# Will this change to a Trainium2 kernel pass its check?

The kernel runs 3 model parts in a row (unet, mamba780, pythia1b) on the 8 cores of one Trainium2 chip. It is written with Tile and Bass and kept as a source tree under src/, which a build step joins into one file. The check builds it, runs it in the instruction-level simulator with the race detector on, and compares the outputs with a reference. The source before the change passes.

## The change

~~~diff
--- a/src/common/consts.py
+++ b/src/common/consts.py
@@ -7,12 +7,13 @@
     ("qsel", "const", 1056, (128, 32), BF),
     ("epsc", "const", 1120, (128, 2), F32),
     ("mhalf", "const", 1152, (128, 1), F32),
-    ("spare", "const", 1216, (128, 1), F32),
+    ("spare", "const", 1216, (128, 4), F32),
     ("negmask", "const", 1376, (128, 128), BF),
     ("sel", "const", 1632, (96, 6, 128), BF),
     ("nsel", "const", 3168, (96, 6), BF),
     ("pswap", "const", 3200, (128, 128), F32),
-    ("dtap", "const", 5184, (128, 5, 4, 128), BF),
+    ("dtap", "const", 5184, (128, 3, 4, 128), BF),
+    ("btap", "const", 8256, (128, 4, 32), BF),
     ("rsel", "const", 1184, (10, 3), BF),
     ("ga", "late", 10752, (128, 128), F32),
     ("gb", "late", 11264, (128, 128), F32),
@@ -70,4 +71,5 @@
         g.memset(t[64:65, :], 1.0)
     g.memset(s.vaug[:, :, :, 64:65], 1.0)
     g.memset(s.vrow_p[:], 0.0)
+    g.memset(s.vrow_t[:, 384:512], 0.0)
 
--- a/src/common/kit.py
+++ b/src/common/kit.py
@@ -20,6 +20,8 @@
     def own(self, ap, n):
         cut = bass.ds(self.pid * n, n)
         return ap[cut] if ap.ndim == 1 else ap[:, cut]
+    def low(self):
+        return bass.ds(self.nc.s_assert_within(self.pid * 32 + 3072, 3072, 3296), 32)
     def own_row(self):
         return bass.ds(self.pid, 1)
     def shared(self, ap):
--- a/src/common/tables.py
+++ b/src/common/tables.py
@@ -1,3 +1,3 @@
-def ahead(k, function):
-    return k.nc.scalar.activation(k.s.spare[:], k.s.mhalf[:], function)
+def ahead(k, function, n=0):
+    return k.nc.scalar.activation(k.s.spare[:, n : n + 1], k.s.mhalf[:], function)
 
--- a/src/common/vectors.py
+++ b/src/common/vectors.py
@@ -8,9 +8,9 @@
     ("gamf", "const", 4480, (128, 12), F32),
     ("skipv", "const", 4544, (128, 3), F32),
     ("dtc", "const", 4576, (96, 5), F32),
-    ("vm", "const", 4608, (128, 23), F32),
+    ("vm", "const", 4608, (128, 19), F32),
     ("vp", "const", 4704, (128, 80), F32),
-    ("vrow_t", "w_pythia", 36864, (4, 640), BF),
+    ("vrow_t", "w_pythia", 36864, (4, 512), BF),
     ("vrow_p", "w_pythia", 38144, (80, 128), BF),
     ("vrow_g", "w_pythia", 38400, (3, 128), BF),
     ("vrow_h", "w_pythia", 38656, (6, 128), BF),
@@ -20,7 +20,7 @@
 ]
 UNET = ("g_r1", "b_r1", "b_c1c", "time", "g_r2", "b_r2", "b_c2c", "g_at", "b_at", "b_o")
 HEAD = dict(bq_own=0, bk_own=1, bv_own=2, bq_sh=3, bk_sh=4, bv_sh=5)
-G_O = 20
+G_O = 16
 COLS = dict(g_a=(0, 16), b_a=(16, 16), g_m=(32, 16), b_m=(48, 16), b_q=(64, 2), b_k=(66, 2), b_v=(68, 2), b_up=(70, 8), cos=(78, 1), sin=(79, 1))
 def head(s, name):
     return s.vu[:, HEAD[name] : HEAD[name] + 1]
@@ -45,17 +45,17 @@
 def mamba(k):
     s, i = k.s, k.i
     taps, g = i["mamba780_taps"][:, :], i["mamba780_g_a"]
-    return [(3, s.vrow_t, [(s.vrow_t[:, 0:384], k.own(taps, 384)), (s.vrow_t[:, 384:640], taps[:, 3072:3328])]),
+    return [(3, s.vrow_t, [(s.vrow_t[:, 0:384], k.own(taps, 384)), (s.vrow_t[:, 480:512], taps[:, k.low()])]),
             (4, s.vrow_g, [(s.vrow_g[:], i["mamba780_g_o"][:].rearrange("(r c) -> r c", c=128))]),
             (5, s.dtsrc, [(s.dtsrc[n : n + 1, :], i["mamba780_" + name][:].unsqueeze(0)) for n, name in enumerate(("dt_bias", "a_log", "skip"))]),
             (6, s.gam, [(s.gam[:, 0:10], g[0:1280].rearrange("(p c) -> p c", c=10)), (s.gam[:, 10:12], g[1280:1536].rearrange("(p c) -> p c", c=2))])]
 def turn_mamba(k):
     nc, s = k.nc, k.s
     t = nc.tensor
-    for n in range(5):
+    for n in range(4):
         t.matmul(k.bank(6, 128, 4, 4 * n), lhsT=s.vrow_t[:, 128 * n : 128 * n + 128], rhs=s.ident[0:4, 0:4], start=True, stop=True)
     t.matmul(k.bank(6, 128, 3, G_O), lhsT=s.vrow_g[:], rhs=s.ident[0:3, 0:3], start=True, stop=True)
-    nc.vector.tensor_copy(s.vm[:], k.bank(6, 128, 23))
+    nc.vector.tensor_copy(s.vm[:], k.bank(6, 128, 19))
     nc.vector.tensor_copy(s.gamf[:], s.gam[:])
     nc.vector.tensor_copy(s.dtrow[:].rearrange("r (a b) -> r a b", a=3)[:, :, 0:6], s.dtsrc[:].unsqueeze(1).broadcast_to([3, 3, 6]))
     t.matmul(k.bank(6, 96, 3, 32), lhsT=s.dtrow[:], rhs=s.ident[0:3, 0:3], start=True, stop=True)
--- a/src/loads.py
+++ b/src/loads.py
@@ -31,7 +31,9 @@
 def qkv(k):
     s, i = k.s, k.i
     u, half = i["mamba780_w_u"], [(0, 5), (5, 10)]
-    return 2, repeated(s.wdt, i["mamba780_w_dt"][:, :], [(0, 10)]) + repeated(s.wu, k.own(u[:, :], 384), half) + repeated(s.wbc, u[:, 3072:3328], half)
+    low = u[:, k.low()]
+    return 2, (repeated(s.wdt, i["mamba780_w_dt"][:, :], [(0, 10)]) + repeated(s.wu, k.own(u[:, :], 384), half)
+               + [(s.wdb, s.wdb[:, 0:10, 96:128], rows(low[0:1280], 10)), (s.wdb, s.wdb[:, 10:12, 96:128], rows(low[1280:1536], 2))])
 def scores(k):
     s, i = k.s, k.i
     return 10, repeated(s.wz, i["mamba780_w_z"][:, :], [(0, 5), (5, 10)])
--- a/src/mamba/gates.py
+++ b/src/mamba/gates.py
@@ -13,9 +13,10 @@
         nc.scalar.activation(s.gate[:, n, :], s.wtmp[:], FN.Silu).then_inc(k.act, 1)
 def grams(k):
     nc, s = k.nc, k.s
-    with k.tc.tile_critical(name="mamba_grams", done={(k.pe, 1): [s.act5[:]], (k.act, 1): [s.gt[:], *k.whole(0)]}):
+    with k.tc.tile_critical(name="mamba_grams", done={(k.pe, 1): [s.bcall[:]], (k.act, 1): [s.gt[:], *k.whole(0)]}):
         for b, at, n in PAIRS:
-            m = nc.tensor.matmul(k.bank(0, 128, n, at), lhsT=s.act5[:, 3, 128 * b : 128 * b + 128], rhs=s.act5[:, 4, T - n : T], start=True, stop=True)
+            for q in range(4):
+                m = nc.tensor.matmul(k.bank(0, 128, n, at), lhsT=s.bcall[:, q, 128 * b : 128 * b + 128], rhs=s.bcall[:, 4 + q, T - n : T], start=q == 0, stop=q == 3)
         m.then_inc(k.pe, 1)
         nc.scalar.wait_ge(k.pe, 1)
         nc.scalar.copy(s.gt[:], k.bank(0, 128, 768)).then_inc(k.act, 1)
--- a/src/mamba/intake.py
+++ b/src/mamba/intake.py
@@ -8,6 +8,7 @@
     g.memset(s.sel5[:], 0.0)
     g.affine_select(out=s.sel5[:], in_=s.sel5[:], compare_op=OP.not_equal, fill=1.0, base=0, pattern=[[-1, 5], [1, 128]], channel_multiplier=-5)
     g.memset(s.u[:, :, UH - 3 : UH], 0.0)
+    g.memset(s.ub[:, UH - 3 : UH], 0.0)
     g.memset(s.ones96[:], 1.0)
 def local_moves(k):
     nc, s = k.nc, k.s
--- a/src/mamba/plan.py
+++ b/src/mamba/plan.py
@@ -3,16 +3,16 @@
     ("wz", "w_mamba", 0, (128, 12, 384), BF),
     ("wmo", "w_mamba", 9216, (128, 24, 192), BF),
     ("wu", "w_mamba", 18432, (128, 12, 384), BF),
-    ("wbc", "w_mamba", 27648, (128, 12, 256), BF),
-    ("wdt", "w_mamba", 33792, (128, 12, 6), BF),
-    ("wdt96", "w_mamba", 33952, (128, 12, 96), BF),
+    ("wdt", "w_mamba", 33024, (128, 12, 6), BF),
+    ("wdb", "w_mamba", 33184, (128, 12, 128), BF),
     *[(f"xf{n}", "late", 2560 + 1536 * n, (128, 2, 384), BF) for n in range(5)],
     ("mgall0", "late", 0, (128, 8, 384), BF),
     ("mgall1", "late", 6144, (128, 8, 384), BF),
     ("mgall2", "w_mamba", 0, (128, 8, 384), BF),
     ("xg", "act", 0, (128, 12, 384), BF),
     ("sel5", "w_unet", 15616, (26, 5, 128), BF),
-    ("act5", "act", 10752, (128, 5, 384), BF),
+    ("act3", "act", 10752, (128, 3, 384), BF),
+    ("bcall", "w_unet", 4096, (32, 8, 384), BF),
     ("gate", "act", 14592, (128, 3, 384), BF),
     ("rbc", "act", 16896, (128, 384), F32),
     ("parts", "act", 18432, (96, 384), BF),
@@ -21,7 +21,9 @@
     *[(f"mloc{n}", "act", 23040 + 768 * n, (128, 384), BF) for n in range(3)],
     ("xres", "act", 25344, (128, 3, 192), BF),
     *[(f"y1_{n}", "act", 26496 + 384 * n, (128, 192), BF) for n in range(3)],
-    ("u", "act", 27648, (128, 5, 400), BF),
+    ("u", "act", 27648, (128, 3, 400), BF),
+    ("ub", "act", 30048, (128, 400), BF),
+    ("bcl", "act", 30848, (32, 384), BF),
     ("sq", "act", 31648, (128, 4, 384), BF),
     ("dtv", "act", 34720, (96, 384), F32),
     ("run", "act", 36256, (96, 384), F32),
--- a/src/mamba/project.py
+++ b/src/mamba/project.py
@@ -1,30 +1,27 @@
-from src.common import stream
+from src.common import exchange, stream
 from src.common.tables import ahead
 from src.common.types import FN, OP
 from src.mamba import intake, steps
 from src.mamba.config import CHUNKS, CUT, ORDER, T, TAIL, UH
-BANK = (4, 5, 0, 1, 4)
-CONV = (2, 7, 6, 2, 7)
-READY = (13, 14, 18, 20, 23)
-SCALED = (15, 16, 17, 18, 26)
-DONE = (21, 22, 24, 25, 27)
-CONV_FREE = (0, 0, 0, 15, 16)
+BANK = (4, 5, 0)
+CONV = (2, 7, 3)
+READY = (13, 14, 18)
+SCALED = (16, 17, 18)
+DONE = (21, 22, 24)
+LOW = slice(96, 128)
 def taps(k):
-    for t in range(5):
+    s, v = k.s, k.nc.vector
+    for t in range(3):
         for j in range(4):
-            k.nc.vector.tensor_scalar(k.s.dtap[:, t, j, :], k.s.ident[:], k.s.vm[:, 4 * t + j : 4 * t + j + 1], None, OP.mult)
+            v.tensor_scalar(s.dtap[:, t, j, :], s.ident[:], s.vm[:, 4 * t + j : 4 * t + j + 1], None, OP.mult)
+    for j in range(4):
+        v.tensor_scalar(s.btap[LOW, j, :], s.ident[LOW, 96:128], s.vm[LOW, 12 + j : 13 + j], None, OP.mult)
 def tensor_engine(k):
     s, t = k.s, k.nc.tensor
     def tile(n, c, i):
-        w, at = (s.wu, 128 * n) if n < 3 else (s.wbc, 128 * (n - 3))
-        return t.matmul(k.bank(BANK[n], 128, T), lhsT=w[:, c, at : at + 128], rhs=s.xg[:, c, :], start=i == 0, stop=i == CHUNKS - 1)
-    def whole(n):
-        for i, c in enumerate(ORDER):
-            m = tile(n, c, i)
-        m.then_inc(k.pe, 1)
+        return t.matmul(k.bank(BANK[n], 128, T), lhsT=s.wu[:, c, 128 * n : 128 * n + 128], rhs=s.xg[:, c, :], start=i == 0, stop=i == CHUNKS - 1)
     def conv(n):
         t.wait_ge(k.dve, SCALED[n])
-        t.wait_ge(k.act, CONV_FREE[n])
         for j in range(4):
             m = t.matmul(k.bank(CONV[n], 128, T), lhsT=s.dtap[:, n, j, :], rhs=s.u[:, n, UH - 3 + j : UH - 3 + j + T], start=j == 0, stop=j == 3)
         m.then_inc(k.pe, 1)
@@ -32,7 +29,7 @@
         if i == 10:
             intake.repeat(k)
         t.wait_ge(k.dve, i + 1)
-        last = [tile(0, c, i), tile(1, c, i), t.matmul(k.bank(6, 96, T), lhsT=s.wdt96[:, c, :], rhs=s.xg[:, c, :], start=i == 0, stop=i == CHUNKS - 1)]
+        last = [tile(0, c, i), tile(1, c, i), t.matmul(k.bank(6, 128, T), lhsT=s.wdb[:, c, :], rhs=s.xg[:, c, :], start=i == 0, stop=i == CHUNKS - 1)]
         if i == CHUNKS - 1:
             for m in last:
                 m.then_inc(k.pe, 1)
@@ -40,61 +37,66 @@
             intake.summed(k, i - 1)
     intake.summed(k, CHUNKS - 1)
     t.wait_ge(k.act, 12)
-    whole(2)
+    for i, c in enumerate(ORDER):
+        m = tile(2, c, i)
+    m.then_inc(k.pe, 1)
     intake.spread(k)
-    whole(3)
-    conv(0), conv(1)
-    t.wait_ge(k.dve, SCALED[0])
-    whole(4)
-    conv(2), conv(3)
-    t.wait_ge(k.dve, SCALED[1])
+    t.wait_ge(k.dve, 14)
+    for j in range(4):
+        m = t.matmul(k.bank(1, 32, T), lhsT=s.btap[LOW, j, :], rhs=s.ub[LOW, UH - 3 + j : UH - 3 + j + T], start=j == 0, stop=j == 3)
+    m.then_inc(k.pe, 1)
+    conv(0)
+    t.wait_ge(k.dve, 13)
+    conv(1)
     for n in range(3):
         for i, c in enumerate(ORDER):
             m = t.matmul(k.bank(5, 128, TAIL, TAIL * n), lhsT=s.wz[:, c, 128 * n : 128 * n + 128], rhs=s.xg[:, c, CUT:T], start=i == 0, stop=i == CHUNKS - 1)
     m.then_inc(k.pe, 1)
-    conv(4)
+    t.wait_ge(k.act, 13)
+    conv(2)
 def vector_engine(k):
     s, v = k.s, k.nc.vector
-    def scaled(n):
-        v.wait_ge(k.pe, READY[n])
-        v.tensor_mul(s.u[:, n, UH : UH + T], k.bank(BANK[n], 128, T), s.rbc[:]).then_inc(k.dve, 1)
     intake.gains(k)
     intake.root(k, pe=17, dve=12)
     v.wait_ge(k.act, 13)
+    v.tensor_mul(s.ub[LOW, UH : UH + T], k.bank(6, 128, T)[LOW], s.rbc[LOW]).then_inc(k.dve, 1)
     v.tensor_mul(s.rem[:], k.bank(6, 96, T), s.rbc[0:96]).then_inc(k.dve, 1)
-    for n in range(4):
-        scaled(n)
+    for n in range(3):
+        v.wait_ge(k.pe, READY[n])
+        v.tensor_mul(s.u[:, n, UH : UH + T], k.bank(BANK[n], 128, T), s.rbc[:]).then_inc(k.dve, 1)
     steps.running_sum(k, act=14, dve=18)
-    scaled(4)
-    v.wait_ge(k.pe, 26)
+    v.wait_ge(k.pe, 23)
     v.tensor_tensor(s.gate24[:], k.bank(5, 128, 3 * TAIL).rearrange("p (n t) -> p n t", n=3), s.rbc[:, CUT:T].unsqueeze(1).broadcast_to([128, 3, TAIL]), OP.mult).then_inc(k.dve, 1)
 def scalar_engine(k):
     s, a = k.s, k.nc.scalar
     def silu(n):
         a.wait_ge(k.pe, DONE[n])
-        a.activation(s.act5[:, n, :], k.bank(CONV[n], 128, T), FN.Silu).then_inc(k.act, 1)
+        a.activation(s.act3[:, n, :], k.bank(CONV[n], 128, T), FN.Silu).then_inc(k.act, 1)
     ahead(k, FN.Softplus)
     intake.squares(k)
     a.wait_ge(k.pe, 19)
     a.copy(s.rbc[:], k.bank(3, 128, T)).then_inc(k.act, 1)
-    steps.positive(k, dve=14)
-    ahead(k, FN.Silu)
-    for n in range(4):
-        silu(n)
-    a.wait_ge(k.dve, 27)
+    steps.positive(k, dve=15)
+    ahead(k, FN.Silu, 1)
+    a.wait_ge(k.pe, 20)
+    a.activation(s.bcl[:], k.bank(1, 32, T), FN.Silu).then_inc(k.act, 1)
+    silu(0), silu(1)
+    a.wait_ge(k.dve, 26)
     a.activation(s.gate24[:], s.gate24[:], FN.Silu).then_inc(k.act, 1)
-    silu(4)
-    ahead(k, FN.Exp).then_inc(k.act, 1)
+    silu(2)
+    ahead(k, FN.Exp, 2).then_inc(k.act, 1)
 def project(k, loads):
     s = k.s
-    x = [getattr(s, f"xf{n}")[:] for n in range(5)] + [s.sel5[:]]
-    done = {(k.pe, 27): [*x, s.wu[:], s.wbc[:], s.wz[:], s.wdt96[:], s.dtap[:], s.ones[:], s.identf[:], s.u[:], s.sq[:], s.rt[:], s.xg[:], *k.whole(*range(8))],
-            (k.act, 21): [s.spare[:], s.mhalf[:], *x[:5], s.act5[:], s.gate24[:], s.dtv[:], s.sq[:], s.rbc[:], s.dtc[:], *k.whole(0, 2, 6, 7)],
-            (k.dve, 27): [*x[:5], s.xg[:], s.gamf[:], s.u[:], s.rem[:], s.run[:], s.parts[:], s.hi[:], s.rt[:], s.rbc[:], s.gate24[:], s.ones96[:], s.dtc[:], *k.whole(0, 4, 5, 6, 7)],
-            (k.pool, 1): [s.rt[:], s.mhalf[:]]}
-    with k.tc.tile_critical(name="mamba_project", done=done):
-        stream.issue(k, done, loads, [(k.dve, 10)])
-        tensor_engine(k)
-        vector_engine(k)
-        scalar_engine(k)
+    x = [getattr(s, f"xf{n}")[:] for n in range(5)]
+    with exchange.opened(k, [s.bcall[:]], 1) as cc:
+        done = {(k.pe, 24): [*x, s.sel5[:], s.wu[:], s.wz[:], s.wdb[:], s.dtap[:], s.btap[:], s.ones[:], s.identf[:], s.u[:], s.ub[:], s.sq[:], s.rt[:], s.xg[:], *k.whole(*range(8))],
+                (k.act, 15): [s.bcl[:]], (k.act, 20): [*x, s.spare[:], s.act3[:], s.gate24[:], s.dtv[:], s.sq[:], s.rbc[:], s.dtc[:], s.mhalf[:], *k.whole(0, 2, 7)],
+                (k.dve, 26): [*x, s.xg[:], s.gamf[:], s.u[:], s.ub[:], s.rem[:], s.run[:], s.parts[:], s.hi[:], s.rt[:], s.rbc[:], s.gate24[:], s.ones96[:], s.dtc[:], *k.whole(0, 4, 5, 6, 7)],
+                (k.pool, 1): [s.rt[:], s.mhalf[:]]}
+        with k.tc.tile_critical(name="mamba_project", done=done):
+            stream.issue(k, done, loads, [(k.dve, 10)])
+            tensor_engine(k)
+            vector_engine(k)
+            scalar_engine(k)
+        exchange.gather(k, cc, [(s.bcall[:], s.bcl[:], "R p f -> S p R f", None)])
 
--- a/src/mamba/ssd.py
+++ b/src/mamba/ssd.py
@@ -52,7 +52,7 @@
         v.wait_ge(k.pe, Y[2 * n + 1])
         if n:
             v.wait_ge(k.act, SQ[n - 1])
-        v.scalar_tensor_tensor(s.wtmp[:], s.act5[:, n, :], s.skipv[:, n : n + 1], k.bank(4 + n % 2, 128, T), OP.mult, OP.add).then_inc(k.dve, 1)
+        v.scalar_tensor_tensor(s.wtmp[:], s.act3[:, n, :], s.skipv[:, n : n + 1], k.bank(4 + n % 2, 128, T), OP.mult, OP.add).then_inc(k.dve, 1)
         v.wait_ge(k.dve, W[n])
         v.tensor_mul(s.wtmp[:], s.wtmp[:], s.gate[:, n, :]).then_inc(k.dve, 1)
         v.wait_ge(k.dve, W[n] + 1)
@@ -67,7 +67,7 @@
     with exchange.opened(k, [d[:] for d in dst], 4) as cc:
         inner = [s.dx[:], s.mm[:], s.wtmp[:], s.msq[:]]
         done = {(k.pe, 15): [*inner, s.sel[:], s.nsel[:], s.parts[:], s.ident[:], s.negmask[:], s.vdt[:], s.ones[:]], (k.act, 9): [*inner, *k.whole(0, 2)],
-                (k.dve, 16): [*inner, s.gt[:], s.act5[:], s.skipv[:], s.gate[:], s.vm[:], s.ssrow[:], *k.whole(4, 5, 6)]}
+                (k.dve, 16): [*inner, s.gt[:], s.act3[:], s.skipv[:], s.gate[:], s.vm[:], s.ssrow[:], *k.whole(4, 5, 6)]}
         for n in range(3):
             done[(k.dve, W[n] + 2)] = [src[n][:]]
         with k.tc.tile_critical(name="mamba_mix", done=done):
--- a/src/mamba/steps.py
+++ b/src/mamba/steps.py
@@ -2,9 +2,9 @@
 from src.mamba.config import T
 def prepare(k):
     nc, s = k.nc, k.s
-    nc.gpsimd.memset(s.wdt96[:], 0.0)
+    nc.gpsimd.memset(s.wdb[:, :, 0:96], 0.0)
     for part in range(3):
-        nc.gpsimd.tensor_copy(s.wdt96[:, :, 32 * part : 32 * part + 6], s.wdt[:])
+        nc.gpsimd.tensor_copy(s.wdb[:, :, 32 * part : 32 * part + 6], s.wdt[:])
     nc.scalar.activation(s.dtc[:, 3:4], s.dtc[:, 1:2], FN.Exp)
     nc.vector.tensor_scalar(s.dtc[:, 4:5], s.dtc[:, 3:4], -1.0, None, OP.mult)
 def positive(k, dve):
--- a/src/mamba/tail.py
+++ b/src/mamba/tail.py
@@ -6,8 +6,8 @@
 def tail(k, loads):
     nc, s = k.nc, k.s
     t, v, a = nc.tensor, nc.vector, nc.scalar
-    every = [s.parts[:], s.pexp[:], s.act5[:], s.vdt[:], s.dtt[:], s.g24[:], s.ex24[:], s.m24[:], s.q24[:], s.ones[:], s.ident[:]]
-    done = {(k.pe, 8): [*every, s.nsel[:], s.negmask[:], s.dtv[:], s.identf[:], *k.whole(0, 2, 4, 5, 6)], (k.act, 1): [s.ex24[:], *k.whole(4)],
+    every = [s.parts[:], s.pexp[:], s.act3[:], s.vdt[:], s.dtt[:], s.g24[:], s.ex24[:], s.m24[:], s.q24[:], s.ones[:], s.ident[:]]
+    done = {(k.pe, 8): [*every, s.bcall[:], s.nsel[:], s.negmask[:], s.dtv[:], s.identf[:], *k.whole(0, 2, 4, 5, 6)], (k.act, 1): [s.ex24[:], *k.whole(4)],
             (k.dve, 11): [s.mg24[:]], (k.dve, 13): [*every, s.sel[:], s.w24[:], s.gate24[:], s.skipv[:], s.vm[:], s.ss24[:], *k.whole(0, 2, 5, 6)]}
     with k.tc.tile_critical(name="mamba_tail", done=done):
         stream.issue(k, done, loads)
@@ -21,11 +21,12 @@
             m = t.matmul(k.bank(6, 128, HEADS, 8 * b), lhsT=s.dtv[0:HEADS, 128 * b : 128 * b + 128], rhs=s.identf[0:HEADS, 0:HEADS], start=True, stop=True)
         m.then_inc(k.pe, 1)
         for b in range(3):
-            m = t.matmul(k.bank(3, 128, TAIL, TAIL * b), lhsT=s.act5[:, 3, 128 * b : 128 * b + 128], rhs=s.act5[:, 4, CUT:T], start=True, stop=True)
+            for q in range(4):
+                m = t.matmul(k.bank(3, 128, TAIL, TAIL * b), lhsT=s.bcall[:, q, 128 * b : 128 * b + 128], rhs=s.bcall[:, 4 + q, CUT:T], start=q == 0, stop=q == 3)
         m.then_inc(k.pe, 1)
         for b in range(3):
             for n in range(3):
-                m = t.matmul(k.bank(b, 128, 128, 128 * n), lhsT=s.act5[:, n, 128 * b : 128 * b + 128], rhs=s.ident[:], start=True, stop=True)
+                m = t.matmul(k.bank(b, 128, 128, 128 * n), lhsT=s.act3[:, n, 128 * b : 128 * b + 128], rhs=s.ident[:], start=True, stop=True)
             m.then_inc(k.pe, 1)
         t.wait_ge(k.dve, 8)
         for h in range(HEADS):
@@ -48,7 +49,7 @@
             v.wait_ge(k.pe, 4 + b)
             v.tensor_tensor(s.vdt[:, b, :].rearrange("p (h e) -> p h e", h=HEADS), k.bank(b, 128, T).rearrange("p (h e) -> p h e", h=HEADS),
                             s.dtt[:, b, :].unsqueeze(2).broadcast_to([128, HEADS, 64]), OP.mult).then_inc(k.dve, 1)
-        v.tensor_tensor(s.w24[:], s.act5[:, 0:3, CUT:T], s.skipv[:].unsqueeze(2).broadcast_to([128, 3, TAIL]), OP.mult).then_inc(k.dve, 1)
+        v.tensor_tensor(s.w24[:], s.act3[:, :, CUT:T], s.skipv[:].unsqueeze(2).broadcast_to([128, 3, TAIL]), OP.mult).then_inc(k.dve, 1)
         v.wait_ge(k.act, 1)
         v.wait_ge(k.dve, 3)
         v.tensor_tensor(s.m24[:], s.ex24[:], s.g24[:].unsqueeze(2).broadcast_to([128, 3, HEADS, TAIL]), OP.mult).then_inc(k.dve, 1)
--- a/src/pythia/plan.py
+++ b/src/pythia/plan.py
@@ -12,8 +12,8 @@
     ("yg", "const", 5184, (24, 2048), BF),
     ("lst", "const", 9280, (24, 4, 6), F32),
     ("lmv", "const", 9376, (24, 4), F32),
-    ("hwa", "w_mamba", 33792, (128, 16, 24), F32),
-    ("ha", "w_mamba", 35328, (128, 16, 24), BF),
+    ("hwa", "w_mamba", 33184, (128, 16, 24), F32),
+    ("ha", "w_mamba", 34720, (128, 16, 24), BF),
     ("hwm", "w_unet", 32768, (128, 16, 24), F32),
     ("pn", "act", 36288, (24, 1536), BF),
     ("hm", "act", 39360, (128, 16, 24), BF),
~~~

## Review

No result stands before this one. The change shrinks B/C projections to 32 columns per core, gathers them with a collective, and moves tiles. Which files make up src/, and where do the mamba, exchange and memory modules lie?

~~~text
$ wc -l src/*
    1 src/NAME
  206 src/build.py
   33 src/common/arena.py
   72 src/common/consts.py
   25 src/common/exchange.py
   41 src/common/groupnorm.py
   27 src/common/kit.py
   28 src/common/stream.py
    2 src/common/tables.py
    8 src/common/types.py
   77 src/common/vectors.py
    6 src/common/warm.py
   45 src/loads.py
   27 src/main.py
   11 src/mamba/config.py
   21 src/mamba/gates.py
   51 src/mamba/intake.py
   45 src/mamba/output.py
   54 src/mamba/plan.py
   99 src/mamba/project.py
   77 src/mamba/ssd.py
   27 src/mamba/steps.py
   64 src/mamba/tail.py
   19 src/pythia/cache.py
    8 src/pythia/config.py
   96 src/pythia/heads.py
   51 src/pythia/intake.py
   35 src/pythia/output.py
   42 src/pythia/plan.py
   51 src/schedule.py
  105 src/unet/attention.py
    5 src/unet/config.py
   75 src/unet/conv.py
   42 src/unet/intake.py
   45 src/unet/plan.py
   53 src/unet/proj.py
   35 src/unet/qkv.py
 1709 total
~~~

The listing shows 37 files, 1709 lines. The order of phases decides which tiles are live together. In what order does src/schedule.py call the phases, and where do mamba project, gates and unet fall?

~~~text
$ cat -n src/schedule.py | sed -n '1,51p'
1	from src import loads
2	from src.common import consts, stream, vectors
3	from src.mamba import gates, intake as m_in, output as m_out, project as m_pr, ssd, steps, tail as m_tail
4	from src.pythia import cache, heads, intake as p_in, output as p_out
5	from src.unet import attention as u_at, conv, intake as u_in, proj, qkv as u_qkv
6	def run(k):
7	    with k.tc.manual_schedule():
8	        unet(k)
9	        mamba(k)
10	        pythia(k)
11	def unet(k):
12	    stream.start(k, loads.start(k), vectors.residues(k), loads.first(k))
13	    consts.first(k)
14	    consts.second(k)
15	    k.read_index()
16	    stream.vectors(k, "unet_biases", vectors.heads(k), loads.second(k))
17	    u_in.intake(k)
18	    conv.first(k, loads.conv0(k), consts.third)
19	    stream.vectors(k, "mamba_vectors", vectors.mamba(k))
20	    vectors.turn_heads(k)
21	    conv.second(k, loads.conv1(k))
22	    stream.vectors(k, "pythia_vectors", vectors.pythia(k))
23	    u_qkv.project(k, loads.qkv(k))
24	    u_at.attend(k, loads.scores(k), loads.keys(k))
25	    vectors.turn_mamba(k)
26	    steps.prepare(k)
27	    vectors.turn_pythia(k)
28	    m_in.prepare(k)
29	    proj.output(k)
30	    m_pr.taps(k)
31	    cache.turn_keys(k, 0, 6, (6, 7))
32	def mamba(k):
33	    proj.send_rows(k)
34	    m_pr.project(k, loads.project(k))
35	    m_in.local_moves(k)
36	    m_tail.tail(k, loads.tail(k))
37	    gates.gate(k, 0)
38	    m_out.tail(k)
39	    p_in.receive(k)
40	    cache.turn_keys(k, 6, 12, (6, 7))
41	    gates.gate(k, 1)
42	    gates.gate(k, 2)
43	    gates.grams(k)
44	def pythia(k):
45	    p_in.norm(k, loads.norm(k))
46	    ssd.mix(k)
47	    heads.heads(k)
48	    p_in.residual(k)
49	    m_out.everything(k)
50	    p_out.down(k)
51	    p_out.finish(k)
~~~

The listing named src/common/exchange.py at 25 lines without its contents. What does exchange.opened allocate, what does gather do with the rearrange string and the last argument, and on which queue does it run?

~~~text
$ cat -n src/common/exchange.py | sed -n '1,25p'
1	from contextlib import contextmanager
2	from src.common.types import GROUP
3	LOCAL = 3
4	@contextmanager
5	def opened(k, outs, pieces):
6	    with k.tc.collective(replica_groups=GROUP, shared_outs=outs, sems=pieces + LOCAL) as cc:
7	        yield cc
8	def exchange(k, cc, moves, form):
9	    left, incs = k.nc.gpsimd.remote_dma_broadcast_local_sem_inc, []
10	    for n, (out, in_, pattern, sizes) in enumerate(moves):
11	        mine = cc.sems[n % LOCAL - LOCAL]
12	        if n >= LOCAL:
13	            cc.wait_inc(mine, left, acquire_for_writing=[moves[n - LOCAL][1]], block_collective=True)
14	        incs.append(cc.remote_dma_broadcast_einops(out, in_, remote_sem=cc.sems[n], sizes=sizes, local_sem=mine, **{form: pattern}))
15	    for n in range(max(0, len(moves) - LOCAL), len(moves)):
16	        cc.wait_inc(cc.sems[n % LOCAL - LOCAL], left, acquire_for_writing=[moves[n][1]], block_collective=True)
17	    for n, inc in enumerate(incs):
18	        cc.wait_inc(cc.sems[n], inc, acquire=[moves[n][0]])
19	def gather(k, cc, moves):
20	    exchange(k, cc, moves, "repeat")
21	def scatter(k, cc, moves):
22	    exchange(k, cc, moves, "rearrange")
23	def channels(pieces, a, b, cols):
24	    rows = [a[32 * r : 32 * r + 32, 0:cols] for r in range(4)] + [b[:, 0:cols]]
25	    return [(pieces[r][:, :, 0:cols], rows[r], "R (p c) f -> S (R p) c f", dict(c=2, p=16)) for r in range(5)]
~~~

The listing named src/mamba/plan.py at 54 lines without its contents. Which tiles lie in the act, w_mamba and late regions, and do ub, bcl, wdb and the shrunken u overlap any of them?

~~~text
$ cat -n src/mamba/plan.py | sed -n '1,54p'
1	from src.common.types import BF, F32
2	TENSORS = [
3	    ("wz", "w_mamba", 0, (128, 12, 384), BF),
4	    ("wmo", "w_mamba", 9216, (128, 24, 192), BF),
5	    ("wu", "w_mamba", 18432, (128, 12, 384), BF),
6	    ("wbc", "w_mamba", 27648, (128, 12, 256), BF),
7	    ("wdt", "w_mamba", 33792, (128, 12, 6), BF),
8	    ("wdt96", "w_mamba", 33952, (128, 12, 96), BF),
9	    *[(f"xf{n}", "late", 2560 + 1536 * n, (128, 2, 384), BF) for n in range(5)],
10	    ("mgall0", "late", 0, (128, 8, 384), BF),
11	    ("mgall1", "late", 6144, (128, 8, 384), BF),
12	    ("mgall2", "w_mamba", 0, (128, 8, 384), BF),
13	    ("xg", "act", 0, (128, 12, 384), BF),
14	    ("sel5", "w_unet", 15616, (26, 5, 128), BF),
15	    ("act5", "act", 10752, (128, 5, 384), BF),
16	    ("gate", "act", 14592, (128, 3, 384), BF),
17	    ("rbc", "act", 16896, (128, 384), F32),
18	    ("parts", "act", 18432, (96, 384), BF),
19	    ("vdt", "act", 19200, (128, 3, 384), BF),
20	    ("gt", "act", 21504, (128, 768), BF),
21	    *[(f"mloc{n}", "act", 23040 + 768 * n, (128, 384), BF) for n in range(3)],
22	    ("xres", "act", 25344, (128, 3, 192), BF),
23	    *[(f"y1_{n}", "act", 26496 + 384 * n, (128, 192), BF) for n in range(3)],
24	    ("u", "act", 27648, (128, 5, 400), BF),
25	    ("sq", "act", 31648, (128, 4, 384), BF),
26	    ("dtv", "act", 34720, (96, 384), F32),
27	    ("run", "act", 36256, (96, 384), F32),
28	    ("rem", "act", 37792, (96, 384), F32),
29	    ("hi", "act", 39328, (96, 384), BF),
30	    ("rt", "act", 40096, (128, 8), F32),
31	    ("dtt", "act", 40128, (128, 3, 6), F32),
32	    ("pexp", "act", 40224, (96, 6, 24), BF),
33	    ("gate24", "act", 40512, (128, 3, 24), F32),
34	    ("xres24", "late", 10240, (24, 192), BF),
35	    ("ones96", "late", 10624, (96, 384), F32),
36	    ("g24", "act", 27648, (128, 3, 24), BF),
37	    ("ex24", "act", 27808, (128, 3, 6, 24), BF),
38	    ("m24", "act", 28672, (128, 3, 6, 24), BF),
39	    ("w24", "act", 29536, (128, 3, 24), F32),
40	    ("q24", "act", 29824, (128, 3, 24), BF),
41	    ("mg24", "act", 29984, (128, 3, 24), BF),
42	    ("ss24", "act", 30144, (1, 24), F32),
43	    ("mg24all", "act", 30240, (128, 8, 72), BF),
44	    ("ss24all", "act", 31392, (8, 24), F32),
45	    ("y1t", "act", 31488, (24, 192), BF),
46	    ("r24", "act", 31872, (24, 2), F32),
47	    ("dx", "act", 27648, (128, 2, 768), BF),
48	    ("mm", "act", 30720, (128, 2, 768), BF),
49	    ("wtmp", "act", 33792, (128, 384), F32),
50	    ("msq", "act", 35328, (128, 384), BF),
51	    ("ssrow", "act", 36096, (128, 9), F32),
52	    ("ssall", "const", 9504, (128, 8, 9), F32),
53	    ("r2", "act", 36160, (128, 6), F32),
54	]
~~~

The listing named src/mamba/project.py at 99 lines without its contents. What semaphore counts does each engine reach in the unchanged phase, and which lines does the change leave in place?

~~~text
$ cat -n src/mamba/project.py | sed -n '1,80p'
1	from src.common import stream
2	from src.common.tables import ahead
3	from src.common.types import FN, OP
4	from src.mamba import intake, steps
5	from src.mamba.config import CHUNKS, CUT, ORDER, T, TAIL, UH
6	BANK = (4, 5, 0, 1, 4)
7	CONV = (2, 7, 6, 2, 7)
8	READY = (13, 14, 18, 20, 23)
9	SCALED = (15, 16, 17, 18, 26)
10	DONE = (21, 22, 24, 25, 27)
11	CONV_FREE = (0, 0, 0, 15, 16)
12	def taps(k):
13	    for t in range(5):
14	        for j in range(4):
15	            k.nc.vector.tensor_scalar(k.s.dtap[:, t, j, :], k.s.ident[:], k.s.vm[:, 4 * t + j : 4 * t + j + 1], None, OP.mult)
16	def tensor_engine(k):
17	    s, t = k.s, k.nc.tensor
18	    def tile(n, c, i):
19	        w, at = (s.wu, 128 * n) if n < 3 else (s.wbc, 128 * (n - 3))
20	        return t.matmul(k.bank(BANK[n], 128, T), lhsT=w[:, c, at : at + 128], rhs=s.xg[:, c, :], start=i == 0, stop=i == CHUNKS - 1)
21	    def whole(n):
22	        for i, c in enumerate(ORDER):
23	            m = tile(n, c, i)
24	        m.then_inc(k.pe, 1)
25	    def conv(n):
26	        t.wait_ge(k.dve, SCALED[n])
27	        t.wait_ge(k.act, CONV_FREE[n])
28	        for j in range(4):
29	            m = t.matmul(k.bank(CONV[n], 128, T), lhsT=s.dtap[:, n, j, :], rhs=s.u[:, n, UH - 3 + j : UH - 3 + j + T], start=j == 0, stop=j == 3)
30	        m.then_inc(k.pe, 1)
31	    for i, c in enumerate(ORDER):
32	        if i == 10:
33	            intake.repeat(k)
34	        t.wait_ge(k.dve, i + 1)
35	        last = [tile(0, c, i), tile(1, c, i), t.matmul(k.bank(6, 96, T), lhsT=s.wdt96[:, c, :], rhs=s.xg[:, c, :], start=i == 0, stop=i == CHUNKS - 1)]
36	        if i == CHUNKS - 1:
37	            for m in last:
38	                m.then_inc(k.pe, 1)
39	        if i:
40	            intake.summed(k, i - 1)
41	    intake.summed(k, CHUNKS - 1)
42	    t.wait_ge(k.act, 12)
43	    whole(2)
44	    intake.spread(k)
45	    whole(3)
46	    conv(0), conv(1)
47	    t.wait_ge(k.dve, SCALED[0])
48	    whole(4)
49	    conv(2), conv(3)
50	    t.wait_ge(k.dve, SCALED[1])
51	    for n in range(3):
52	        for i, c in enumerate(ORDER):
53	            m = t.matmul(k.bank(5, 128, TAIL, TAIL * n), lhsT=s.wz[:, c, 128 * n : 128 * n + 128], rhs=s.xg[:, c, CUT:T], start=i == 0, stop=i == CHUNKS - 1)
54	    m.then_inc(k.pe, 1)
55	    conv(4)
56	def vector_engine(k):
57	    s, v = k.s, k.nc.vector
58	    def scaled(n):
59	        v.wait_ge(k.pe, READY[n])
60	        v.tensor_mul(s.u[:, n, UH : UH + T], k.bank(BANK[n], 128, T), s.rbc[:]).then_inc(k.dve, 1)
61	    intake.gains(k)
62	    intake.root(k, pe=17, dve=12)
63	    v.wait_ge(k.act, 13)
64	    v.tensor_mul(s.rem[:], k.bank(6, 96, T), s.rbc[0:96]).then_inc(k.dve, 1)
65	    for n in range(4):
66	        scaled(n)
67	    steps.running_sum(k, act=14, dve=18)
68	    scaled(4)
69	    v.wait_ge(k.pe, 26)
70	    v.tensor_tensor(s.gate24[:], k.bank(5, 128, 3 * TAIL).rearrange("p (n t) -> p n t", n=3), s.rbc[:, CUT:T].unsqueeze(1).broadcast_to([128, 3, TAIL]), OP.mult).then_inc(k.dve, 1)
71	def scalar_engine(k):
72	    s, a = k.s, k.nc.scalar
73	    def silu(n):
74	        a.wait_ge(k.pe, DONE[n])
75	        a.activation(s.act5[:, n, :], k.bank(CONV[n], 128, T), FN.Silu).then_inc(k.act, 1)
76	    ahead(k, FN.Softplus)
77	    intake.squares(k)
78	    a.wait_ge(k.pe, 19)
79	    a.copy(s.rbc[:], k.bank(3, 128, T)).then_inc(k.act, 1)
80	    steps.positive(k, dve=14)
~~~

project.py printed up to line 80 and gave counts, banks and waits; exchange.py shows gpsimd waits per piece. Hazards named: bcall in w_unet, bcl against tail tiles, banks 1 and 3, counts. Who lies in w_unet?

~~~text
$ grep -rnE '"w_unet"' src
src/mamba/plan.py:14:    ("sel5", "w_unet", 15616, (26, 5, 128), BF),
src/pythia/plan.py:3:    ("pdown", "w_unet", 0, (128, 8, 2048), BF),
src/pythia/plan.py:8:    ("kn", "w_unet", 18432, (128, 24, 256), BF),
src/pythia/plan.py:17:    ("hwm", "w_unet", 32768, (128, 16, 24), F32),
src/common/arena.py:5:    "w_unet": (0, 34560),
src/unet/plan.py:3:    ("wc1", "w_unet", 0, (128, 3, 10, 160), BF),
src/unet/plan.py:4:    ("wc2", "w_unet", 9600, (128, 3, 10, 160), BF),
src/unet/plan.py:5:    ("wqkv", "w_unet", 19200, (128, 10, 576), BF),
src/unet/plan.py:6:    ("wo0", "w_unet", 30720, (64, 8, 160), BF),
src/unet/plan.py:8:    ("wos", "w_unet", 33280, (64, 4, 160), BF),
src/unet/plan.py:11:    ("mix0_all", "w_unet", 4096, (64, 8, 512), BF),
src/unet/plan.py:34:    ("y0b", "w_unet", 12288, (32, 512), BF),
src/unet/plan.py:35:    ("y0tok", "w_unet", 13312, (128, 4, 160), BF),
src/unet/plan.py:36:    ("y0a", "w_unet", 14592, (128, 512), BF),
src/unet/plan.py:39:    ("mixtok0", "w_unet", 0, (128, 4, 64), BF),
src/unet/plan.py:40:    ("mixtok1", "w_unet", 512, (128, 4, 64), BF),
src/unet/plan.py:41:    ("mixtoks", "w_unet", 1024, (128, 2, 64), BF),
src/unet/plan.py:42:    ("mix0", "w_unet", 1280, (64, 512), BF),
src/unet/plan.py:43:    ("mix1", "w_unet", 2304, (64, 512), BF),
src/unet/plan.py:44:    ("mixs", "w_unet", 3328, (64, 256), BF),
~~~

bcall, bytes 4096 to 10240 of w_unet, lies inside pdown (8 x 2048 x 2 = 32768 bytes from 0) and over mix0_all, also at 4096. At which load stage is pdown filled, and what stands in the load lists for project, tail and norm?

~~~text
$ cat -n src/loads.py | sed -n '1,45p'
1	def rows(src, c):
2	    return src.rearrange("(p c) n -> p c n", c=c)
3	def taps(w, src):
4	    return [(w, w[:, j], rows(src[j], 10)) for j in (1, 0, 2)]
5	def attention(k, n, own, sh):
6	    src, w = k.i["unet_w_" + n], k.s.wqkv
7	    return [(w, w[:, :, own : own + 128], rows(k.own(src[:, :], 128), 10)), (w, w[:, :, sh : sh + 64], rows(k.shared(src[:, :]), 10))]
8	def repeated(w, src, cuts):
9	    main = rows(src[0:1280], 10)
10	    return [(w, w[:, lo:hi, :], main[:, lo:hi, :]) for lo, hi in cuts] + [(w, w[:, 10:12, :], rows(src[1280:1536], 2))]
11	def by_chunk(w, src, n):
12	    chunks = src.rearrange("(c p) n -> p c n", p=128)
13	    step = chunks.shape[1] // n
14	    return [(w, w[:, step * i : step * i + step, :], chunks[:, step * i : step * i + step, :]) for i in range(n)]
15	def cache(w, src):
16	    by_position = src[:, 0].rearrange("b s e -> s b e")
17	    return [(w, w[:, b : b + 8, :], by_position[:, b : b + 8, :]) for b in (0, 8, 16)]
18	def start(k):
19	    return 0, [(k.s.xt, k.s.xt[:], k.i["unet_x"][:, :].rearrange("(a p) c -> p a c", p=128))]
20	def first(k):
21	    return 1, taps(k.s.wc1, k.i["unet_w_c1"])
22	def second(k):
23	    return 4, attention(k, "q", 0, 256)[0:1] + attention(k, "k", 128, 320)[0:1]
24	def conv0(k):
25	    return 6, taps(k.s.wc2, k.i["unet_w_c2"]) + attention(k, "q", 0, 256)[1:] + attention(k, "k", 128, 320)[1:] + attention(k, "v", 384, 512)[0:1]
26	def conv1(k):
27	    s, out = k.s, k.i["unet_w_o"]
28	    by_head = out[0:1024, :].rearrange("(r h p) n -> h p r n", h=2, p=64)
29	    return 12, (attention(k, "v", 384, 512)[1:] + [(s.wos, s.wos[:], out[1024:1280, :].rearrange("(i p) n -> p i n", p=64)), (s.wo0, s.wo0[:], by_head[0]), (s.wo1, s.wo1[:], by_head[1])]
30	                + by_chunk(k.s.pq, k.i["pythia1b_w_q"][:, :], 2))
31	def qkv(k):
32	    s, i = k.s, k.i
33	    u, half = i["mamba780_w_u"], [(0, 5), (5, 10)]
34	    return 2, repeated(s.wdt, i["mamba780_w_dt"][:, :], [(0, 10)]) + repeated(s.wu, k.own(u[:, :], 384), half) + repeated(s.wbc, u[:, 3072:3328], half)
35	def scores(k):
36	    s, i = k.s, k.i
37	    return 10, repeated(s.wz, i["mamba780_w_z"][:, :], [(0, 5), (5, 10)])
38	def keys(k):
39	    return 13, cache(k.s.kn, k.i["pythia1b_k_past"])
40	def project(k):
41	    return 7, by_chunk(k.s.wmo, k.i["mamba780_w_o"][:, :], 3) + by_chunk(k.s.pup, k.i["pythia1b_w_up"][:, :], 8)
42	def tail(k):
43	    return 2, by_chunk(k.s.pk, k.i["pythia1b_w_k"][:, :], 2) + by_chunk(k.s.pv, k.i["pythia1b_w_v"][:, :], 2)
44	def norm(k):
45	    return 6, cache(k.s.val, k.i["pythia1b_v_past"]) + by_chunk(k.s.po, k.i["pythia1b_w_o"][:, :], 2) + by_chunk(k.s.pdown, k.i["pythia1b_w_down"][:, :], 8)
~~~

pdown is filled in loads.norm, line 45, used by p_in.norm after gates.grams in schedule.py, so program order puts the gram reads of bcall first. How does proj.send_rows open and fill its collective before project, and what last uses w_unet bytes 4096 to 10240?

~~~text
$ cat -n src/unet/proj.py | sed -n '1,53p'
1	from src.common import exchange
2	from src.common.types import OP
3	from src.common.vectors import UNET
4	from src.common.warm import busy
5	from src.unet.config import T
6	def output(k):
7	    nc, s = k.nc, k.s
8	    t, v, a = nc.tensor, nc.vector, nc.scalar
9	    steps = [(s.wos[:, i, :], s.mixs_all[:].rearrange("p r f -> p (r f)")[:, i * T : i * T + T]) for i in range(4)]
10	    steps += [(w[:, r, :], mix[:, r, :]) for w, mix in ((s.wo0, s.mix0_all), (s.wo1, s.mix1_all)) for r in range(8)]
11	    xf = [getattr(s, f"xf{n}") for n in range(5)]
12	    with exchange.opened(k, [p[:] for p in xf], 5) as cc:
13	        done = {(k.pe, 2): [s.wos[:], s.wo0[:], s.wo1[:], s.mixs_all[:], s.mix0_all[:], s.mix1_all[:]], (k.pe, 5): [s.qsel[:], s.pb[:], s.ident[:], s.ones[:], *k.whole(6)],
14	                (k.dve, 1): [s.y0a[:]], (k.dve, 2): [s.y0b[:], s.x1a[:], s.x1b[:], s.uvec[:], *k.whole(0, 2)], (k.act, 3): [s.y0tok[:], s.pb[:], *k.whole(2, 4, 5)]}
15	        with k.tc.tile_critical(name="unet_proj", done=done):
16	            for lo, hi in ((0, 4), (4, 12), (12, 20)):
17	                if lo == 12:
18	                    busy(k, 12, 6)
19	                for n in range(lo, hi):
20	                    m = t.matmul(k.bank(2)[32 * (n % 4) : 32 * (n % 4) + 32], lhsT=steps[n][0][:, 4:160:5], rhs=steps[n][1], start=n < 4, stop=n >= 16)
21	                if hi == 20:
22	                    m.then_inc(k.pe, 1)
23	                for n in range(lo, hi):
24	                    for q in range(4):
25	                        m = t.matmul(k.bank(0)[32 * q : 32 * q + 32], lhsT=steps[n][0][:, q:160:5], rhs=steps[n][1], start=n == 0, stop=n == 19)
26	            m.then_inc(k.pe, 1)
27	            a.wait_ge(k.pe, 1)
28	            a.copy(s.pb[:], k.bank(2)).then_inc(k.act, 1)
29	            t.wait_ge(k.act, 1)
30	            t.matmul(k.bank(1, 32), lhsT=s.qsel[:], rhs=s.pb[:], start=True, stop=True).then_inc(k.pe, 1)
31	            for tile, (y, x1, ps) in enumerate(((s.y0a, s.x1a, k.bank(0)), (s.y0b, s.x1b, k.bank(1, 32)))):
32	                v.wait_ge(k.pe, 2 + tile)
33	                v.scalar_tensor_tensor(y[:], ps, s.uvec[0 : ps.shape[0], UNET.index("b_o"), tile : tile + 1], x1[:], OP.add, OP.add).then_inc(k.dve, 1)
34	            t.wait_ge(k.dve, 1)
35	            for g in range(4):
36	                m = t.matmul(k.bank(4, 128, 128, g * 128), lhsT=s.y0a[:, g * 128 : g * 128 + 128], rhs=s.ident[:], start=True, stop=True)
37	            m.then_inc(k.pe, 1)
38	            t.wait_ge(k.dve, 2)
39	            for g in range(4):
40	                m = t.matmul(k.bank(5, 128, 32, 32 * g), lhsT=s.y0b[:, g * 128 : g * 128 + 128], rhs=s.ident[0:32, 0:32], start=True, stop=True)
41	            m.then_inc(k.pe, 1)
42	            tok = s.y0tok[:].rearrange("p g (m r) -> p g r m", r=5)
43	            a.wait_ge(k.pe, 4)
44	            for g in range(4):
45	                m = a.copy(tok[:, g, 0:4, :], k.bank(4, 128, 128, g * 128).rearrange("p (r m) -> p r m", r=4))
46	            m.then_inc(k.act, 1)
47	            a.wait_ge(k.pe, 5)
48	            a.copy(tok[:, :, 4, :], k.bank(5, 128, 128).rearrange("p (g m) -> p g m", g=4)).then_inc(k.act, 1)
49	        exchange.gather(k, cc, exchange.channels(xf, s.y0a, s.y0b, 384))
50	def send_rows(k):
51	    rows = k.y0d[:, 0:1280].rearrange("(a p) c -> p a c", p=128)
52	    with exchange.opened(k, [rows], 1) as cc:
53	        exchange.gather(k, cc, [(rows, k.s.y0tok[:], "R p a c -> S p a (R c)", None)])
~~~

proj.py line 13 releases mix0_all at pe 2 of unet_proj, and send_rows opens its own collective of one piece just before project. exchange.py lines 17 and 18 acquire the arrival. How many increments do mamba intake functions add on pe, dve, act and pool, and which banks do they fill?

~~~text
$ cat -n src/mamba/intake.py | sed -n '1,51p'
1	import concourse.bass as bass
2	from src.common.types import FN, OP
3	from src.mamba.config import CHUNKS, CUT, D, EPS, ORDER, OUT, T, UH
4	def chunk(s, c):
5	    return getattr(s, f"xf{c % 5}")[:, c // 5, :]
6	def prepare(k):
7	    g, s = k.nc.gpsimd, k.s
8	    g.memset(s.sel5[:], 0.0)
9	    g.affine_select(out=s.sel5[:], in_=s.sel5[:], compare_op=OP.not_equal, fill=1.0, base=0, pattern=[[-1, 5], [1, 128]], channel_multiplier=-5)
10	    g.memset(s.u[:, :, UH - 3 : UH], 0.0)
11	    g.memset(s.ones96[:], 1.0)
12	def local_moves(k):
13	    nc, s = k.nc, k.s
14	    nc.sync.dma_start(out=k.y0d[:, 1280:1536], in_=k.y0d[:, 0:256])
15	    mine = bass.ds(k.pid * OUT, OUT)
16	    nc.sync.dma_start(out=s.xres24[:], in_=k.y0d[CUT:T, mine])
17	    nc.sync.dma_start(out=s.xres[:], in_=k.y0d[0:T, mine].rearrange("(a p) c -> p a c", p=128))
18	    nc.sync.dma_start(out=k.o[0][:, :], in_=k.y0d[:, 0:1280])
19	def repeat(k):
20	    for n in range(2):
21	        for a in range(5):
22	            m = k.nc.tensor.matmul(k.bank(n, 128, T), lhsT=k.s.sel5[:, a, :], rhs=chunk(k.s, 2 * a + n)[0:26], start=a == 0, stop=a == 4)
23	        m.then_inc(k.pe, 1)
24	def gains(k):
25	    for i, c in enumerate(ORDER):
26	        if c >= 10:
27	            k.nc.vector.wait_ge(k.pe, i)
28	        k.nc.vector.tensor_scalar(k.s.xg[:, c, :], chunk(k.s, c) if c < 10 else k.bank(c - 10, 128, T), k.s.gamf[:, c : c + 1], None, OP.mult).then_inc(k.dve, 1)
29	def squares(k):
30	    for i, c in enumerate(ORDER):
31	        if i >= 4:
32	            k.nc.scalar.wait_ge(k.pe, i - 3)
33	        if c >= 10:
34	            k.nc.scalar.wait_ge(k.dve, i + 1)
35	        k.nc.scalar.activation(k.s.sq[:, i % 4, :], chunk(k.s, c) if c < 10 else k.bank(c - 10, 128, T), FN.Square).then_inc(k.act, 1)
36	def summed(k, i):
37	    k.nc.tensor.wait_ge(k.act, i + 1)
38	    for tt in range(3):
39	        m = k.nc.tensor.matmul(k.bank(7, 128, 1, tt), lhsT=k.s.sq[:, i % 4, 128 * tt : 128 * tt + 128], rhs=k.s.ones[:, 0:1], start=i == 0 and tt == 0, stop=i == CHUNKS - 1,
40	                               skip_group_check=True)
41	    m.then_inc(k.pe, 1)
42	def root(k, pe, dve):
43	    k.nc.vector.wait_ge(k.pe, pe)
44	    k.nc.vector.tensor_scalar(k.s.rt[:, 0:3], k.bank(7, 128, 3), 1.0 / D, EPS, OP.mult, OP.add).then_inc(k.dve, 1)
45	    k.nc.gpsimd.wait_ge(k.dve, dve + 1)
46	    k.nc.gpsimd.tensor_tensor(k.s.rt[:, 4:7], k.s.rt[:, 0:3], k.s.mhalf[:].broadcast_to([128, 3]), OP.pow).then_inc(k.pool, 1)
47	def spread(k):
48	    k.nc.tensor.wait_ge(k.pool, 1)
49	    for tt in range(3):
50	        m = k.nc.tensor.matmul(k.bank(3, 128, 128, 128 * tt), lhsT=k.s.rt[:, 4 + tt : 5 + tt].broadcast_to([128, 128]), rhs=k.s.identf[:], start=True, stop=True)
51	    m.then_inc(k.pe, 1)
~~~

The running sum was seen only as a call in project.py, with dve=18 kept by the change, and positive now has dve=15. Which counts, tiles and banks do positive and running_sum wait on and touch?

~~~text
$ cat -n src/mamba/steps.py | sed -n '1,27p'
1	from src.common.types import FN, OP
2	from src.mamba.config import T
3	def prepare(k):
4	    nc, s = k.nc, k.s
5	    nc.gpsimd.memset(s.wdt96[:], 0.0)
6	    for part in range(3):
7	        nc.gpsimd.tensor_copy(s.wdt96[:, :, 32 * part : 32 * part + 6], s.wdt[:])
8	    nc.scalar.activation(s.dtc[:, 3:4], s.dtc[:, 1:2], FN.Exp)
9	    nc.vector.tensor_scalar(s.dtc[:, 4:5], s.dtc[:, 3:4], -1.0, None, OP.mult)
10	def positive(k, dve):
11	    k.nc.scalar.wait_ge(k.dve, dve)
12	    k.nc.scalar.activation(k.s.dtv[:], k.s.rem[:], FN.Softplus, bias=k.s.dtc[:, 0:1]).then_inc(k.act, 1)
13	def running_sum(k, act, dve):
14	    s, v = k.s, k.nc.vector
15	    v.wait_ge(k.act, act)
16	    v.tensor_scalar(s.rem[:], s.dtv[:], s.dtc[:, 4:5], None, OP.mult).then_inc(k.dve, 1)
17	    v.wait_ge(k.dve, dve + 1)
18	    v.tensor_tensor_scan(s.run[:], s.ones96[:], s.rem[:], 0.0, OP.mult, OP.add).then_inc(k.dve, 1)
19	    v.wait_ge(k.dve, dve + 2)
20	    v.tensor_copy(s.parts[:], s.run[:]).then_inc(k.dve, 1)
21	    v.wait_ge(k.dve, dve + 3)
22	    v.tensor_tensor(s.rem[:], s.run[:], s.parts[:], OP.subtract).then_inc(k.dve, 1)
23	    v.wait_ge(k.dve, dve + 4)
24	    v.tensor_copy(s.parts[32:64], s.rem[32:64]).then_inc(k.dve, 1)
25	    v.tensor_copy(s.hi[64:96], s.rem[64:96]).then_inc(k.dve, 1)
26	    v.wait_ge(k.dve, dve + 6)
27	    v.tensor_tensor(s.parts[64:96], s.rem[64:96], s.hi[64:96], OP.subtract).then_inc(k.dve, 1)
~~~

intake.py and steps.py give pe 20 for the new low convolution (12 summed plus 2 repeat plus 3 last plus low, u2, spread), dve 14 for ub, 15 for rem, 19 to 25 for the sum. Which outs and patterns do the later collectives in output.py use, and where do they open relative to bcl's send?

~~~text
$ cat -n src/mamba/output.py | sed -n '1,45p'
1	from src.common import exchange
2	from src.common.types import OP, X
3	from src.mamba.config import EPS, OUT, TAIL
4	INNER = 3072
5	def tail(k):
6	    nc, s = k.nc, k.s
7	    with exchange.opened(k, [s.mg24all[:], s.ss24all[:]], 2) as cc:
8	        exchange.gather(k, cc, [(s.mg24all[:], s.mg24[:].rearrange("p n t -> p (n t)"), "R p f -> S p R f", None), (s.ss24all[:], s.ss24[:], "R p f -> S (R p) f", None)])
9	    done = {(k.pe, 2): [s.mg24all[:], s.ss24all[:], s.onesf[:], s.wmo[:]], (k.dve, 2): [s.y1t[:], s.r24[:], s.xres24[:], *k.whole(6, 7)], (k.pool, 1): [s.r24[:], s.mhalf[:]]}
10	    with k.tc.tile_critical(name="mamba_tail_out", done=done):
11	        for c in range(24):
12	            m = nc.tensor.matmul(k.bank(6, TAIL, OUT), lhsT=s.mg24all[:, c // 3, TAIL * (c % 3) : TAIL * (c % 3) + TAIL], rhs=s.wmo[:, c, :], start=c == 0, stop=c == 23)
13	        m.then_inc(k.pe, 1)
14	        nc.tensor.matmul(k.bank(7, TAIL, 1), lhsT=s.ss24all[:], rhs=s.onesf[0:8, 0:1], start=True, stop=True).then_inc(k.pe, 1)
15	        nc.vector.wait_ge(k.pe, 2)
16	        nc.vector.tensor_scalar(s.r24[:, 0:1], k.bank(7, TAIL, 1), 1.0 / INNER, EPS, OP.mult, OP.add).then_inc(k.dve, 1)
17	        nc.gpsimd.wait_ge(k.dve, 1)
18	        nc.gpsimd.tensor_tensor(s.r24[:, 1:2], s.r24[:, 0:1], s.mhalf[0:TAIL], OP.pow).then_inc(k.pool, 1)
19	        nc.vector.wait_ge(k.pool, 1)
20	        nc.vector.scalar_tensor_tensor(s.y1t[:], k.bank(6, TAIL, OUT), s.r24[:, 1:2], s.xres24[:], OP.mult, OP.add).then_inc(k.dve, 1)
21	def everything(k):
22	    nc, s = k.nc, k.s
23	    v = nc.vector
24	    rows = [k.y1d[128 * tt : 128 * tt + 128, :] for tt in range(3)]
25	    x = [s.mgall0, s.mgall1, s.mgall2]
26	    with exchange.opened(k, rows, 3) as cc:
27	        done = {(k.pe, 3): [*(m[:] for m in x), s.wmo[:]], (k.pool, 1): [s.r2[:], s.mhalf[:]], (k.dve, 5): [s.ssall[:], s.r2[:], s.xres[:], *k.whole(0, 2, 4)]}
28	        for tt in range(3):
29	            done[(k.dve, 3 + tt)] = done.get((k.dve, 3 + tt), []) + [getattr(s, f"y1_{tt}")[:]]
30	        with k.tc.tile_critical(name="mamba_out", done=done):
31	            v.reduce_sum(s.r2[:, 0:3], s.ssall[:].rearrange("p r f -> p (r f)").rearrange("p (q t) -> p t q", t=3), axis=X).then_inc(k.dve, 1)
32	            v.wait_ge(k.dve, 1)
33	            v.tensor_scalar(s.r2[:, 0:3], s.r2[:, 0:3], 1.0 / INNER, EPS, OP.mult, OP.add).then_inc(k.dve, 1)
34	            nc.gpsimd.wait_ge(k.dve, 2)
35	            nc.gpsimd.tensor_tensor(s.r2[:, 3:6], s.r2[:, 0:3], s.mhalf[:].broadcast_to([128, 3]), OP.pow).then_inc(k.pool, 1)
36	            v.wait_ge(k.pool, 1)
37	            for tt in range(3):
38	                for c in range(24):
39	                    m = nc.tensor.matmul(k.bank(2 * tt, 128, OUT), lhsT=x[c % 3][:, c // 3, 128 * tt : 128 * tt + 128], rhs=s.wmo[:, c, :], start=c == 0, stop=c == 23)
40	                m.then_inc(k.pe, 1)
41	                v.wait_ge(k.pe, tt + 1)
42	                v.scalar_tensor_tensor(getattr(s, f"y1_{tt}")[:], k.bank(2 * tt, 128, OUT), s.r2[:, 3 + tt : 4 + tt], s.xres[:, tt, :], OP.mult, OP.add).then_inc(k.dve, 1)
43	        exchange.gather(k, cc, [(rows[tt], getattr(s, f"y1_{tt}")[:], "R p c -> S p (R c)", None) for tt in range(3)])
44	    for tt in range(3):
45	        nc.sync.dma_start(out=k.o[1][128 * tt : 128 * tt + 128, :], in_=rows[tt])
~~~

output.py line 8 uses the same pattern for mg24all, and its collective opens after gather waits on bcl's send. The inside of lib's send lowering stays unread. Does the changed kernel pass the build, race detector and reference comparison?

## Verdict

1. The change computes 32 B/C rows per core (wdb, ub, btap, bcl) and gathers them into bcall; tail and grams sum four 32-row products.
2. Counts: pe 17 after summed; u2 18, spread 19, low convolution 20, conv0 21, conv1 22, wz 23, conv2 24. On dve: root 13, ub 14, rem 15, u 16 to 18, sum 19 to 25 (steps.py), gate24 26. Every new wait in the diff fits, and no cycle shows.
3. Banks: bank 1 was read by squares and gains before act 12; conv2 waits act 13 before bank 3; conv1 waits dve 17, so wz may take bank 5.
4. bcall (w_unet 4096 to 10240) lies over mix0_all, released at pe 2 of unet_proj, and pdown, loaded in norm after grams. Its arrival is acquired in exchange.py line 18.
5. bcl lies under mg24all; exchange.py line 16 waits on Pool for its send before output.py opens that collective.
6. Open but light: lowering of the 32-partition send, which uses the mg24all pattern. The weightiest risk, bcall's life, likely holds: passes.

Forecast: passes.

## The check

~~~text
tile_stack_unet_mamba780_pythia1b.py: 35 modules, 1552 lines
Relative error of output 0 in the simulator: 3.061e-03
Relative error of output 1 in the simulator: 4.607e-03
Relative error of output 2 in the simulator: 5.397e-03
1 passed
~~~

## What the pass rests on

The check passed with relative errors of 3.061e-03, 4.607e-03 and 5.397e-03, so the forecast held. The new low convolution reads ub, which the vector engine fills at dve 14, with one wait in between. Does taking out that wait in src/mamba/project.py make the check fail, and by which message?

In src/mamba/project.py the tensor engine waits for dve 14 before the four btap matmuls. That count is the vector multiplication of bank 6 rows 96 to 128 by rbc into ub. The waits ahead of it, act 12 and pool 1 in spread, come before rbc is copied, so they do not cover ub. Without the wait the matmuls likely read ub columns that hold nothing written through ub except the three zeroed columns, and bank 1, bcl and bcall would then carry B and C rows from unfilled input.

~~~diff
--- a/src/mamba/project.py
+++ b/src/mamba/project.py
@@ -41,7 +41,6 @@
         m = tile(2, c, i)
     m.then_inc(k.pe, 1)
     intake.spread(k)
-    t.wait_ge(k.dve, 14)
     for j in range(4):
         m = t.matmul(k.bank(1, 32, T), lhsT=s.btap[LOW, j, :], rhs=s.ub[LOW, UH - 3 + j : UH - 3 + j + T], start=j == 0, stop=j == 3)
     m.then_inc(k.pe, 1)
~~~

Bad read: the first low convolution matmul likely stops on bytes of ub reported as uninitialized or potentially conflicting, before the race detector names the matmul and the vector write.

~~~text
tile_stack_unet_mamba780_pythia1b.py: 35 modules, 1551 lines
E   concourse.bass_interp.WorkerFailure: Worker process crashed during simulation: 1 (exit code 1), 2 (exit code 1), 3 (exit code 1), 5 (exit code 1), 6 (exit code 1), 7 (exit code 1), 8 (exit code 1)
E   Worker 1 raised RuntimeError: Attempt to read data for sbuf tensor timed_kernel/ub_209 (id: 123) accessed memory that's partially uninitialized [len(self.mem_ids) = 192]
E   caused by RuntimeError: in instruction I-1884: OpDebugInfo(OpDebugInfoData { op_name: None, tensorizer_id: None, filename: Some("tile_stack_unet_mamba780_pythia1b.py"), lineno: Some(508), bass_funcname: Some("mamba_project__tensor_engine"), kernel_name: Some("test_tile_stack_unet_mamba780_pythia1b:timed_kernel"), 
E   (The other workers' errors are in this exception's `raised`, and on stderr.)
1 failed
~~~

## Why

In src/mamba/project.py the vector engine multiplies rows 96 to 128 of bank 6 by rbc into ub and raises dve to 14; the tensor engine waits for that count before the four btap matmuls read ub. By docs/trainium-docs/programming-models/02-tile.md, no waits come from Tile between the instructions inside a tc.tile_critical body. The changed kernel passed; with this wait alone removed, worker 1 stopped in tensor_engine on a partially uninitialized read of ub. The runs do not isolate the rest of the change, such as bcall's life in w_unet or the send of bcl. In mamba_project, before the change and in the version that passed, each convolution matmul group stood behind a dve wait covering the multiplication that filled its input, and the passing version without the btap group's wait failed.

Read before the verdict: src/schedule.py:1-51, src/common/exchange.py:1-25, src/mamba/plan.py:1-54, src/mamba/project.py:1-80, src/loads.py:1-45, src/unet/proj.py:1-53, src/mamba/intake.py:1-51, src/mamba/steps.py:1-27, src/mamba/output.py:1-45.
